# Will this change to a Trainium2 kernel pass its check?

The kernel runs 3 model parts in a row (falcon3, mt5d, qwen306) on the 8 cores of one Trainium2 chip. It is written with Tile and Bass and kept as a source tree under src/, which a build step joins into one file. The check builds it, runs it in the instruction-level simulator with the race detector on, and compares the outputs with a reference. The source before the change passes.

## The change

~~~diff
--- a/src/qwen306/ffn.py
+++ b/src/qwen306/ffn.py
@@ -17,11 +17,9 @@
     k.section.uses("P", parts_in, k.c.ident)
     k.section.uses("VPA", p.x, out, b)
     return k.V.up(k.dve.tensor_tensor(out[:], b[:, 0:128].rearrange("p (i n) -> p i n", i=8), p.x[:], ALU.add))
-def hidden(k, sums, bank, behind):
+def hidden(k, factor, bank):
     p = k.q
     b = k.bank[bank]
-    factor = p.norm.factors(k.bank[sums])
-    behind()
     k.P.wait(p.norm.ready, *p.w_in["gate"], *p.w_in["up"])
     columns(k, b, p.gate, p.h, 3, 8, 16, plain)
     k.V.wait(columns(k, b, p.up, p.h, 3, 8, 16, plain, at=48), factor)
@@ -30,8 +28,8 @@
     k.A.wait(scaled)
     act = k.A.up(k.act.activation(p.act[:], p.g[:, 0, :], ACT.Silu))
     k.V.wait(act)
-    k.section.uses("P", p.gate, p.up, p.h, p.hid)
-    k.section.uses("V", p.g, p.act, p.r, b)
+    k.section.uses("P", p.gate, p.up, p.h)
+    k.section.uses("V", p.g, p.act, p.r, p.hid, b)
     return k.V.up(k.dve.tensor_tensor(p.hid[:].rearrange("p m n -> p (m n)"), p.act[:], p.g[:, 1, :], ALU.mult))
 def rows(k, total_in, banks):
     p, c = k.q, k.c
--- a/src/schedule.py
+++ b/src/schedule.py
@@ -156,7 +156,11 @@
         p.x_in = q_ffn.total(k, p.sum1, 5, p.x)
         p.norm.begin(p.x[:], "qwen306_g_m", p.x_in, p.h)
         warm(k, 7, 3)
-        hid = q_ffn.hidden(k, 6, 0, lambda: tables(k, SILU))
+        factor = p.norm.factors(k.bank[6])
+        tables(k, SILU)
+    with Section(k):
+        hid = q_ffn.hidden(k, factor, 0)
+    with Section(k):
         q_ffn.parts(k, p.down, p.hid, 3, 2, p.part[1], hid, p.w_in["down"])
         warm(k, 7, 8)
     k.x.to_first(p.sum2[:], lambda r: p.sum2[:, r, :], p.part[1][:])
~~~

## Review

The change splits one section of src/schedule.py into three and moves the factors call out of hidden in src/qwen306/ffn.py. What do the lines around the change in src/schedule.py hold, and how is Section used there?

~~~text
$ cat -n src/schedule.py | sed -n '100,179p'
100	        qkv.query(k, "wcq", 1, sums=0)
101	        k.G.wait(p.q_in)
102	    down.send(k, 1)
103	    memory.tail(k)
104	    with Section(k):
105	        q_load.keys(k, 0, 5)
106	        cross.first(k)
107	    with Section(k):
108	        cross.second(k)
109	        out.add_to_x(k, "wco", 1)
110	        p.norm.begin(p.x[:], "mt5d_g_m", p.x_in)
111	        p.norm.scaled(k.bank[2], p.hn[:], (3, 3))
112	        k.section.uses("V", p.hn)
113	    k.x.gather(p.h_all[:], p.hn[:].rearrange("p i n -> p (i n)"), "R p f -> S p R f")
114	    with Section(k):
115	        tables(k, GELU)
116	        reduce.add_up(k, 1, 4, k.A)
117	    with Section(k):
118	        k.w.hold_for(p.h_all)
119	        q_load.keys(k, 5, 8)
120	        q_load.front(k)
121	        m_ffn.run(k)
122	    m_ffn.send(k)
123	def qwen306(k):
124	    p = k.q
125	    with Section(k):
126	        tables(k, LN_EXP)
127	        k.pool.memset(p.qrow[:], 0.0)
128	        k.pool.memset(p.sum2[:], 0.0)
129	        p.zeroed = k.G.up(k.pool.memset(p.qpad[:], 0.0))
130	        warm(k, 5, 2)
131	        k.turner.run(k, 16, (0, 1, 2, 3, 7))
132	        reduce.rows(k, (4, 6))
133	        k.section.uses("G", p.qpad, p.qrow, p.sum2)
134	    reduce.send(k)
135	    with Section(k):
136	        k.w.hold_sent(k.m.next)
137	        q_load.values(k, 0, 8)
138	        q_load.rest(k)
139	        q_qkv.take_x(k, 4)
140	        warm(k, 7, 4)
141	        q_qkv.turn(k, *q_qkv.project(k, 5))
142	        warm(k, 7, 5)
143	        full, s2 = q_attention.scores(k)
144	        done = q_attention.rows(k, full, s2)
145	        warm(k, 5, 7)
146	        q_attention.mixed(k, done)
147	        q_ffn.parts(k, p.wo, p.mix, 2, 2, p.part[0], p.mix_in, p.w_in["wo"])
148	    q_ffn.send(k, p.sum1, p.part[0])
149	    k.is_first = k.sp.partition_id() == 0
150	    reduce.store(k)
151	    with Section(k):
152	        m_reduce.run(k, (3, 4))
153	        warm(k, 7, 4)
154	    m_reduce.send(k)
155	    with Section(k):
156	        p.x_in = q_ffn.total(k, p.sum1, 5, p.x)
157	        p.norm.begin(p.x[:], "qwen306_g_m", p.x_in, p.h)
158	        warm(k, 7, 3)
159	        hid = q_ffn.hidden(k, 6, 0, lambda: tables(k, SILU))
160	        q_ffn.parts(k, p.down, p.hid, 3, 2, p.part[1], hid, p.w_in["down"])
161	        warm(k, 7, 8)
162	    k.x.to_first(p.sum2[:], lambda r: p.sum2[:, r, :], p.part[1][:])
163	    with Section(k):
164	        y2 = q_ffn.total(k, p.sum2, 3, p.y2T)
165	        q_ffn.rows(k, y2, (5, 6))
166	    m_reduce.store(k)
167	    q_ffn.store(k)
168	def run(tc, ins, outs):
169	    k = Kernel(tc, ins, outs)
170	    k.c = Consts(k)
171	    k.f, k.m, k.q = plan.Plan(k.arena), m_plan.Plan(k.arena), q_plan.Plan(k.arena)
172	    f, m, q = k.f, k.m, k.q
173	    m.norm = Columns(k, m_config.TILES, m_config.COLS, m_config.DIM, m.sq, m.hg, m.r)
174	    q.norm = Columns(k, q_config.TILES, q_config.SEQ, q_config.DIM, q.sq, q.hg, q.r)
175	    k.turner = cache.Turner(k)
176	    into = (*f.mix_all, *f.x1_all, f.ssq_all, f.x1_own, *f.part_in, m.k_all, *m.v_all, m.ck_all, m.cv_all, m.h_all, m.part_in, m.next_in, q.sum1, q.sum2)
177	    k.x = Exchange(k, 22, [t[:] for t in into] + [t[:, :] for t in (k.y0_all, k.y1_all, k.tail_all)])
178	    with tc.manual_schedule():
179	        falcon3(k)
~~~

Those lines show the stretch from line 155 to line 161 as one section before the change, with total, norm.begin, warm, hidden and parts in it. What does src/qwen306/ffn.py do in hidden, parts and total, and which tiles and engines does each name?

~~~text
$ cat -n src/qwen306/ffn.py | sed -n '1,75p'
1	from src.common.arena import BF16
2	from src.common.kernel import ACT, ALU
3	from src.common.products import added, columns, plain
4	def parts(k, w, src, depth, bank, out, after, loaded):
5	    b = k.bank[bank]
6	    k.P.wait(after, *loaded)
7	    k.A.wait(columns(k, b, w, src, 8, depth, 16))
8	    k.section.finish(k.A.up(k.act.copy(out[:], b[:, 0:128])), out)
9	    k.section.uses("P", w, src)
10	    k.section.uses("A", b)
11	def send(k, dst, src):
12	    k.x.gather(dst[:], src[:], "R p f -> S p R f")
13	def total(k, parts_in, bank, out):
14	    p = k.q
15	    b = k.bank[bank]
16	    k.V.wait(added(k, b, lambda s: parts_in[:, s, :], 128), p.x_in)
17	    k.section.uses("P", parts_in, k.c.ident)
18	    k.section.uses("VPA", p.x, out, b)
19	    return k.V.up(k.dve.tensor_tensor(out[:], b[:, 0:128].rearrange("p (i n) -> p i n", i=8), p.x[:], ALU.add))
20	def hidden(k, sums, bank, behind):
21	    p = k.q
22	    b = k.bank[bank]
23	    factor = p.norm.factors(k.bank[sums])
24	    behind()
25	    k.P.wait(p.norm.ready, *p.w_in["gate"], *p.w_in["up"])
26	    columns(k, b, p.gate, p.h, 3, 8, 16, plain)
27	    k.V.wait(columns(k, b, p.up, p.h, 3, 8, 16, plain, at=48), factor)
28	    wide = p.r[:].unsqueeze(1).to_broadcast([128, 6, 16])
29	    scaled = k.V.up(k.dve.tensor_tensor(p.g[:].rearrange("p i (m n) -> p (i m) n", n=16), b[:, 0:96].rearrange("p (m n) -> p m n", n=16), wide, ALU.mult))
30	    k.A.wait(scaled)
31	    act = k.A.up(k.act.activation(p.act[:], p.g[:, 0, :], ACT.Silu))
32	    k.V.wait(act)
33	    k.section.uses("P", p.gate, p.up, p.h, p.hid)
34	    k.section.uses("V", p.g, p.act, p.r, b)
35	    return k.V.up(k.dve.tensor_tensor(p.hid[:].rearrange("p m n -> p (m n)"), p.act[:], p.g[:, 1, :], ALU.mult))
36	def rows(k, total_in, banks):
37	    p, c = k.q, k.c
38	    k.P.wait(total_in)
39	    for h in range(2):
40	        b = k.bank[banks[h]].bitcast(BF16)
41	        for i in range(4):
42	            full = k.pe.transpose(b[0:16, 128 * i:128 * i + 128], p.y2T[:, 4 * h + i, :], c.ident[:])
43	        line, copy = (k.A, k.act.copy) if h else (k.V, k.dve.tensor_copy)
44	        line.wait(k.P.up(full))
45	        dst = p.y2r[:, 512 * h:512 * h + 512].rearrange("p (c n m) -> p c m n", c=2, m=2)
46	        line.up(copy(dst, b[0:16, 0:512].rearrange("p (c m n) -> p c m n", c=2, m=2)))
47	    k.section.uses("P", p.y2T, c.ident)
48	    k.section.uses("VA", p.y2r, *(k.bank[i] for i in banks))
49	def store(k):
50	    k.sp.dma_start(out=k.outs[2][:, :], in_=k.q.y2r[:])
~~~

src/qwen306/ffn.py lines 20 to 35 show hidden: old uses gives p.hid to P, new gives it to V; parts also lists src for P. Where is the class Section defined, and which lines in src name it?

~~~text
$ grep -rnE 'class |def uses|Section\(|\.section\b *=' src
src/schedule.py:15:    with Section(k):
src/schedule.py:34:    with Section(k):
src/schedule.py:37:    with Section(k):
src/schedule.py:40:        with Section(k):
src/schedule.py:46:    with Section(k):
src/schedule.py:52:    with Section(k):
src/schedule.py:56:    with Section(k):
src/schedule.py:70:    with Section(k):
src/schedule.py:76:    with Section(k):
src/schedule.py:84:    with Section(k):
src/schedule.py:87:    with Section(k):
src/schedule.py:93:    with Section(k):
src/schedule.py:95:    with Section(k):
src/schedule.py:104:    with Section(k):
src/schedule.py:107:    with Section(k):
src/schedule.py:114:    with Section(k):
src/schedule.py:117:    with Section(k):
src/schedule.py:125:    with Section(k):
src/schedule.py:135:    with Section(k):
src/schedule.py:151:    with Section(k):
src/schedule.py:155:    with Section(k):
src/schedule.py:163:    with Section(k):
src/qwen306/plan.py:3:class Plan:
src/qwen306/cache.py:2:class Turner:
src/common/arena.py:11:class Arena:
src/common/arena.py:32:class Region:
src/common/lines.py:1:class Counter:
src/common/lines.py:9:class Line(Counter):
src/common/lines.py:21:class Section:
src/common/lines.py:29:        self.k.section = self
src/common/lines.py:34:    def uses(self, engines, *tensors):
src/common/lines.py:48:        self.k.section = None
src/common/stream.py:3:class Stream:
src/common/stream.py:27:class Batch:
src/common/consts.py:16:class Consts:
src/common/exchange.py:10:class Exchange:
src/common/norms.py:15:class Columns:
src/common/kernel.py:10:class Kernel:
src/common/kernel.py:13:        self.counters, self.section = [], None
src/mt5d/plan.py:3:class Plan:
(43 lines in all)
~~~

The class search put Section at src/common/lines.py line 21. What do uses, finish and the section's exit do with the tensors and engines named?

~~~text
$ cat -n src/common/lines.py | sed -n '1,70p'
1	class Counter:
2	    def __init__(self, k, name):
3	        self.sem, self.n, self.base = k.tc.alloc_semaphore(name), 0, 0
4	        k.counters.append(self)
5	    def up(self, ins, by=1):
6	        ins.then_inc(self.sem, by)
7	        self.n += by
8	        return self, self.n
9	class Line(Counter):
10	    def __init__(self, k, eng, name):
11	        super().__init__(k, name)
12	        self.eng, self.seen, self.name = eng, {}, name
13	    def wait(self, *marks):
14	        for m in marks:
15	            if m is None:
16	                continue
17	            who, n = m
18	            if n > who.base and n > self.seen.get(who, 0):
19	                self.eng.wait_ge(who.sem, n - who.base)
20	                self.seen[who] = n
21	class Section:
22	    def __init__(self, k):
23	        self.k, self.done, self.rest = k, {}, {}
24	    def __enter__(self):
25	        for c in self.k.counters:
26	            c.base = c.n
27	        self.body = self.k.tc.tile_critical(done=self.done)
28	        self.body.__enter__()
29	        self.k.section = self
30	        return self
31	    def finish(self, mark, *tensors):
32	        who, n = mark
33	        self.done.setdefault((who.sem, n - who.base), []).extend(t[:] for t in tensors)
34	    def uses(self, engines, *tensors):
35	        for t in tensors:
36	            self.rest.setdefault(id(t), (t, set()))[1].update(engines)
37	    def __exit__(self, *exc):
38	        if exc[0] is None:
39	            for c in self.k.counters:
40	                if c.n > c.base:
41	                    self.finish((c, c.n))
42	            for t, engines in self.rest.values():
43	                lines = [getattr(self.k, e) for e in engines]
44	                lines = [c for c in lines if c.n > c.base]
45	                assert lines, f"no engine of {engines} has a mark here: {t.name}"
46	                for c in lines:
47	                    self.finish((c, c.n), t)
48	        self.k.section = None
49	        return self.body.__exit__(*exc)
~~~

src/common/lines.py lines 13 to 20 show that a mark at or below the base set on entry (line 26) adds no wait, so factor and p.norm.ready from an earlier section would add none; line 45 asserts a mark. The open part is what factors and begin write and on which engines. What do begin, factors and ready in the class Columns of src/common/norms.py declare with uses?

~~~text
$ cat -n src/common/norms.py | sed -n '1,75p'
1	from src.common.kernel import ACT, ALU
2	from src.common.warm import warm
3	def rsqrt(k, out, total, dim, after):
4	    k.A.wait(after)
5	    k.A.wait(k.A.up(k.act.activation(out, total, ACT.Ln, bias=k.c.eps[0:out.shape[0], :], scale=1.0 / dim)))
6	    return k.A.up(k.act.activation(out, out, ACT.Exp, scale=-0.5))
7	def across(k, out, col, diag, bank, t, after):
8	    c = k.c
9	    k.V.wait(after)
10	    d = k.V.up(k.dve.tensor_scalar(diag[:, t, :], c.ident_f[:], col, None, ALU.mult))
11	    k.P.wait(d)
12	    mm = k.P.up(k.pe.matmul(bank[:, 0:128], c.ones_f[:], diag[:, t, :], start=True, stop=True))
13	    k.A.wait(mm)
14	    return k.A.up(k.act.copy(out, bank[:, 0:128]))
15	class Columns:
16	    def __init__(self, k, tiles, tokens, dim, sq, gained, factor):
17	        self.k, self.tiles, self.tokens, self.dim = k, tiles, tokens, dim
18	        self.sq, self.gained, self.factor, self.read = sq, gained, factor, None
19	    def begin(self, x, gain, after, out=None):
20	        k = self.k
21	        r = self.tiles // 2
22	        out = self.gained if out is None else out
23	        k.V.wait(after)
24	        wide = k.c.col(gain).unsqueeze(3).to_broadcast([128, r, 2, self.tokens])
25	        split = "p (r m) n -> p r m n"
26	        self.ready = k.V.up(k.dve.tensor_tensor(out[:].rearrange(split, m=2), x.rearrange(split, m=2), wide, ALU.mult))
27	        k.A.wait(after, self.read)
28	        self.squares = k.A.up(k.act.activation(self.sq[:], x, ACT.Square))
29	        k.section.uses("V", out, k.c.cols)
30	    def sums(self, bank, column=None):
31	        k, n = self.k, self.tokens
32	        k.P.wait(self.squares)
33	        for i in range(self.tiles):
34	            mm = k.pe.matmul(bank[:, 0:n], k.c.ones[:], self.sq[:, i, :], start=i == 0, stop=i == self.tiles - 1)
35	        if column is not None:
36	            for i in range(self.tiles):
37	                mm = k.pe.matmul(bank[0:n, 64:65], self.sq[:, i, :], k.c.ones[:, 0:1], start=False, stop=i == self.tiles - 1, skip_group_check=True)
38	        self.read = k.P.up(mm)
39	        k.section.uses("P", self.sq, k.c.ones)
40	        k.section.uses("A", bank, k.c.eps)
41	        return self.read
42	    def factors(self, bank, column=None):
43	        k, n = self.k, self.tokens
44	        mark = self.sums(bank, column)
45	        done = rsqrt(k, self.factor[:], bank[:, 0:n], self.dim, mark)
46	        if column is not None:
47	            done = rsqrt(k, column, bank[0:n, 64:65], self.dim, mark)
48	        k.section.uses("VA", self.factor)
49	        return done
50	    def scaled(self, bank, out, warming):
51	        k = self.k
52	        warm(k, *warming)
53	        factor = self.factors(bank)
54	        m = out.shape[2]
55	        k.V.wait(factor, self.ready)
56	        wide = self.factor[:, 0:m].unsqueeze(1).to_broadcast([128, self.tiles, m])
57	        return k.V.up(k.dve.tensor_tensor(out, self.gained[:, :, 0:m], wide, ALU.mult))
~~~

src/common/norms.py lines 29, 39, 40 and 48 declare the output and gain under V, sq and ones under P, bank and eps under A, and the factor tile under V and A. The marks in w_in are the other open side of the waits at src/qwen306/ffn.py lines 6 and 25. Where in src is w_in set?

~~~text
$ grep -rnE 'w_in\b|def tables|def hold|SILU|LN_EXP|finish\(|\.hid\b|\.gate\b|\.up\b,|p\.down' src
src/schedule.py:10:LN_EXP, SILU, GELU = "natural_log_exp_and_others", "silu_and_others", "gelu_apprx_tanh_and_others"
src/schedule.py:11:def tables(k, name):
src/schedule.py:16:        tables(k, LN_EXP)
src/schedule.py:64:        ffn.finish(k, lambda: tables(k, SILU))
src/schedule.py:77:        tables(k, LN_EXP)
src/schedule.py:126:        tables(k, LN_EXP)
src/schedule.py:147:        q_ffn.parts(k, p.wo, p.mix, 2, 2, p.part[0], p.mix_in, p.w_in["wo"])
src/schedule.py:159:        hid = q_ffn.hidden(k, 6, 0, lambda: tables(k, SILU))
src/schedule.py:160:        q_ffn.parts(k, p.down, p.hid, 3, 2, p.part[1], hid, p.w_in["down"])
src/qwen306/plan.py:5:        self.w_in = {}
src/qwen306/plan.py:11:        self.gate = D.take("q_gate", [128, 8, 384], BF16, (M_SELF, Q_FFN))
src/qwen306/plan.py:45:        self.hid = E.take("q_hid", [128, 3, 16], BF16, live)
src/qwen306/attention.py:45:        k.P.wait(p.w_in["v_past"][i // 2])
src/qwen306/ffn.py:8:    k.section.finish(k.A.up(k.act.copy(out[:], b[:, 0:128])), out)
src/qwen306/ffn.py:25:    k.P.wait(p.norm.ready, *p.w_in["gate"], *p.w_in["up"])
src/qwen306/ffn.py:26:    columns(k, b, p.gate, p.h, 3, 8, 16, plain)
src/qwen306/ffn.py:27:    k.V.wait(columns(k, b, p.up, p.h, 3, 8, 16, plain, at=48), factor)
src/qwen306/ffn.py:33:    k.section.uses("P", p.gate, p.up, p.h, p.hid)
src/qwen306/ffn.py:35:    return k.V.up(k.dve.tensor_tensor(p.hid[:].rearrange("p m n -> p (m n)"), p.act[:], p.g[:, 1, :], ALU.mult))
src/qwen306/cache.py:11:            k.P.wait(free.get(bank), p.w_in["k_rows"][b // 2])
src/qwen306/load.py:4:    k.q.w_in[name] = [k.w.load(dst, dst[:].rearrange("p (c m) n -> p c (m n)", m=2), src)]
src/qwen306/load.py:7:    k.q.w_in[name] = [k.w.load(dst, dst[:], k.ins["qwen306_" + source].rearrange("(k p) n -> p k n", p=128))]
src/qwen306/load.py:13:        k.q.w_in.setdefault(name, []).append(mark)
src/qwen306/qkv.py:27:    k.P.wait(p.norm.ready, *p.w_in["wq"], *p.w_in["wk"], *p.w_in["wv"])
src/common/lines.py:31:    def finish(self, mark, *tensors):
src/common/lines.py:41:                    self.finish((c, c.n))
src/common/lines.py:47:                    self.finish((c, c.n), t)
src/common/stream.py:15:        self.k.section.finish(mark, tensor)
src/common/stream.py:17:    def hold(self, *marks):
src/common/stream.py:19:    def hold_sent(self, tensor):
src/common/stream.py:23:    def hold_for(self, *tensors):
src/common/stream.py:35:        self.k.section.finish(mark, *self.tensors.values())
src/mt5d/reduce.py:15:    k.section.finish(k.A.up(k.act.copy(p.y1r[:].rearrange("p (c n m) -> p c m n", c=3, m=2), src)), p.y1r)
src/mt5d/plan.py:5:        self.w_in = {}
src/mt5d/plan.py:24:        self.gate = B.take("m_gate", [128, 6, 256], BF16, (F_FFN2, M_FFN))
src/mt5d/plan.py:54:        self.hid = E.take("m_hid", [128, 2, 192], BF16, (M_FFN, M_FFN))
src/mt5d/memory.py:6:    k.P.wait(*p.w_in["mem"])
src/mt5d/memory.py:17:    k.P.wait(*p.memT_in, *p.w_in["wck"], *p.w_in["wcv"])
src/mt5d/ffn.py:6:    k.P.wait(*p.w_in["gate"], *p.w_in["up"], *p.w_in["down"])
src/mt5d/ffn.py:7:    for i, w in enumerate((p.gate, p.up)):
(77 lines in all)
~~~

In which docs pages is tile_critical with done, as src/common/lines.py line 27 calls it, described, and under what rules?

~~~text
$ grep -rnE 'tile_critical|done=' docs
(library or docs, not printed)
~~~

The w_in search pointed to src/qwen306/load.py and src/common/stream.py, where lines 15 and 35 call finish. Under which semaphore and in which section is a load declared done, and what do hold_sent and hold_for wait on?

~~~text
$ cat -n src/common/stream.py | sed -n '1,45p'
1	from src.common.lines import Counter
2	DEPTH = 6
3	class Stream:
4	    def __init__(self, k):
5	        self.k, self.line = k, k.S
6	        self.slots = [Counter(k, f"w{i}") for i in range(DEPTH)]
7	        self.depth, self.marks = 4, []
8	    def load(self, tensor, dst, src):
9	        slot = self.slots[len(self.marks) % DEPTH]
10	        self.line.wait((slot, slot.n))
11	        if len(self.marks) >= self.depth:
12	            self.line.wait(self.marks[-self.depth])
13	        mark = slot.up(self.line.eng.dma_start(out=dst, in_=src), 16)
14	        self.marks.append(mark)
15	        self.k.section.finish(mark, tensor)
16	        return mark
17	    def hold(self, *marks):
18	        self.line.wait(*marks)
19	    def hold_sent(self, tensor):
20	        sp = self.line.eng
21	        sp.clobber_nop([sp.lower_ap(tensor[:])])
22	        self.k.section.uses("P", tensor)
23	    def hold_for(self, *tensors):
24	        sp = self.line.eng
25	        sp.keepalive_nop([sp.lower_ap(t[:]) for t in tensors])
26	        self.k.section.uses("P", *tensors)
27	class Batch:
28	    def __init__(self, k, name, engine):
29	        self.k, self.count, self.tensors, self.engine = k, Counter(k, name), {}, engine
30	    def load(self, tensor, dst, src):
31	        self.count.up(self.engine.dma_start(out=dst, in_=src), 16)
32	        self.tensors[id(tensor)] = tensor
33	    def close(self):
34	        mark = (self.count, self.count.n)
35	        self.k.section.finish(mark, *self.tensors.values())
36	        return mark
~~~

src/common/stream.py line 15 lists each tensor that Stream.load loads. The docs search pointed to docs/trainium-docs/programming-models/02-tile.md lines 118 to 160. What must done list, what does the entry wait for, and what falls to an exception?

~~~text
$ cat -n docs/trainium-docs/programming-models/02-tile.md | sed -n '114,172p'
(library or docs, not printed)
~~~

For a section with done=, docs/trainium-docs/programming-models/02-tile.md line 153 says that Tile orders each body instruction behind what came before on the tensors it touches, and that a later instruction depending on what the body did with a listed tile waits until the value listed for that tile is reached. By line 160 Tile warns and keeps the drains when done= does not list some tensor that was placed by alloc_sbuf_tensor_at or is written in the context, and it does the same for a body in which a sem_clear or a dma_reset stands. src/common/products.py serves hidden, total and parts. Which engine marks and tensors do added, columns and plain contribute?

~~~text
$ cat -n src/common/products.py | sed -n '1,60p'
1	from src.common.tokens import pairs
2	def plain(i):
3	    return slice(128 * i, 128 * i + 128)
4	def columns(k, bank, w, src, tiles, depth, tokens, how=pairs, at=0):
5	    for i in range(tiles):
6	        for j in range(depth):
7	            mm = k.pe.matmul(bank[:, at + tokens * i:at + tokens * i + tokens], w[:, j, how(i)], src[:, j, :],
8	                             start=at == 0 and i == 0 and j == 0, stop=j == depth - 1, skip_group_check=True)
9	    return k.P.up(mm)
10	def added(k, bank, parts, width, last=None):
11	    for s in range(8):
12	        mm = k.pe.matmul(bank[:, 0:width], k.c.ident[:], parts(s), start=s == 0, stop=s == 7 and last is None)
13	    if last is not None:
14	        mm = k.pe.matmul(bank[:, 0:width], k.c.ident[:], last, start=False, stop=True)
15	    return k.P.up(mm)
~~~

Sections one and three hold the warm calls at src/schedule.py lines 158 and 161. What does src/common/warm.py access, and does it mark P and list its tensors?

~~~text
$ cat -n src/common/warm.py | sed -n '1,40p'
1	def warm(k, bank, count):
2	    k.P.wait(k.c.zero_in)
3	    for _ in range(count):
4	        mm = k.pe.matmul(k.bank[bank][:], k.c.zero[:, 0:128], k.c.zero[:], start=True, stop=True)
5	    k.section.uses("P", k.c.zero, k.bank[bank])
6	    return k.P.up(mm)
~~~

src/common/warm.py lines 5 and 6 list zero and the bank under P and mark P. Does the changed kernel pass the check?

## Verdict

1. The change splits one section into three at src/schedule.py lines 155 to 161 and lists q_hid under V where V now finishes it.
2. Lost waits. Line.wait (src/common/lines.py 18) skips marks at or below the entry base, so P on q_h, V on q_r and P on q_hid lose their explicit waits. By line 153 of the Tile page, in a section with done= Tile itself orders body instructions behind earlier work on their tensors. q_h is listed under V (norms.py 29), q_r under V and A (norms.py 48), q_hid under V, and each writer has marked that line.
3. Listing. In section two P reads gate, up and q_h; V uses q_r and bank 0 in the scaled multiply after waiting for P, and q_g, q_act and q_hid in its last multiply after waiting for A's Silu. In section three parts lists down, q_hid, bank 2 and part[1]; warm lists zero and bank 7. Each listed engine has a mark, so the assert at lines.py 45 holds and no new tensor is left out.
4. Weights. Their DMA marks were already from earlier sections; Stream.load lists each tensor at its slot's value.
5. Counts. By line 157 of the page, Tile offsets each wait_ge of the body on a listed semaphore by what that semaphore had counted when the section began. Sections run in program order on P, A and V, with no backward wait seen.
6. The heaviest risk is q_hid between V and P; its V listing closes it. The sources of Tile's lowering were not read.

Forecast: passes.

## The check

~~~text
tile_stack_falcon3_mt5d_qwen306.py: 41 modules, 1742 lines
Relative error of output 0 in the simulator: 4.502e-03
Relative error of output 1 in the simulator: 7.206e-03
Relative error of output 2 in the simulator: 7.350e-03
1 passed
~~~

## What the pass rests on

The changed kernel passed, which agrees with the verdict. In the new middle section V writes q_hid last, and the next section reads it on P without a wait of its own. Does the kernel fail when q_hid is listed there under P again, as in the old source?

The V listing of q_hid at src/qwen306/ffn.py line 32 (the uses call for V) tells Tile that q_hid is finished only at V's last mark of the middle section. The wait on hid in parts is skipped, since that mark lies at the next section's base. With q_hid listed under P, its listed value is P's last mark, which comes before V's scaling, Silu and the multiply that writes q_hid. The down matmuls on P should then likely read q_hid before the write.

~~~diff
--- a/src/qwen306/ffn.py
+++ b/src/qwen306/ffn.py
@@ -28,8 +28,8 @@
     k.A.wait(scaled)
     act = k.A.up(k.act.activation(p.act[:], p.g[:, 0, :], ACT.Silu))
     k.V.wait(act)
-    k.section.uses("P", p.gate, p.up, p.h)
-    k.section.uses("V", p.g, p.act, p.r, p.hid, b)
+    k.section.uses("P", p.gate, p.up, p.h, p.hid)
+    k.section.uses("V", p.g, p.act, p.r, b)
     return k.V.up(k.dve.tensor_tensor(p.hid[:].rearrange("p m n -> p (m n)"), p.act[:], p.g[:, 1, :], ALU.mult))
 def rows(k, total_in, banks):
     p, c = k.q, k.c
~~~

The build should succeed and the run should fail at the down matmul: likely a bad read of q_hid (uninitialized or potentially conflicting bytes), else a RaceCondition between the DVE write and the PE read of q_hid.

~~~text
tile_stack_falcon3_mt5d_qwen306.py: 41 modules, 1742 lines
E   concourse.bass_interp.WorkerFailure: Worker process crashed during simulation: 1 (exit code 1), 2 (exit code 1), 3 (exit code 1), 4 (exit code 1), 5 (exit code 1), 6 (exit code 1), 7 (exit code 1), 8 (exit code 1)
E   Worker 1 raised RuntimeError: Attempt to read data for sbuf tensor timed_kernel/q_hid_269 (id: 182) accessed memory that's potentially conflicting with
E     - timed_kernel/f_part_in1_130 (debug: Some(OpDebugInfo(OpDebugInfoData { op_name: None, tensorizer_id: None, filename: Some("tile_stack_falcon3_mt5d_qwen306.py"), lineno: Some(28), bass_funcname: Some("common_arena__Arena.place"), kernel_name: Some("test_tile_stack_falcon3_mt5d_qwen306:timed_kernel"), 
E    [len(self.mem_ids) = 184]
E   caused by RuntimeError: in instruction I-3375: OpDebugInfo(OpDebugInfoData { op_name: None, tensorizer_id: None, filename: Some("tile_stack_falcon3_mt5d_qwen306.py"), lineno: Some(749), bass_funcname: Some("common_products__columns"), kernel_name: Some("test_tile_stack_falcon3_mt5d_qwen306:timed_kernel"), 
E   (The other workers' errors are in this exception's `raised`, and on stderr.)
1 failed
~~~

## Why

In the changed kernel, hidden in src/qwen306/ffn.py writes q_hid on V, and parts reads it on P in the next section. The mark passed to parts is no higher than that section's base, so Line.wait in src/common/lines.py adds no wait. The V listing ties q_hid to V's last mark, the multiply that writes it; P's last mark precedes that multiply. The changed kernel passed; with only that listing moved to P, all 8 workers crashed, and worker 1's message names a read of q_hid in columns. The runs do not isolate the handovers of q_h and q_r. In these runs q_hid held where it crossed sections listed under the writing engine, and failed where it crossed listed under P.

Read before the verdict: src/schedule.py:100-179, src/qwen306/ffn.py:1-75, src/common/lines.py:1-70, src/common/norms.py:1-75, src/common/stream.py:1-45, docs/trainium-docs/programming-models/02-tile.md:114-172, src/common/products.py:1-60, src/common/warm.py:1-40.
